# Will this change to a Trainium2 kernel pass its check?

The kernel runs 3 model parts in a row (ditl, mixerb, mamba370) on the 8 cores of one Trainium2 chip. It is written with Tile and Bass and kept as a source tree under src/, which a build step joins into one file. The check builds it, runs it in the instruction-level simulator with the race detector on, and compares the outputs with a reference. The source before the change passes.

## The change

~~~diff
--- a/src/common/kit.py
+++ b/src/common/kit.py
@@ -11,7 +11,7 @@
     k.X = SimpleNamespace(**{n: tc.alloc_semaphore("x_" + n, fresh=True) for n in arrivals})
     return k
 def start_counts(k):
-    return SimpleNamespace(pe=0, act=0, dve=0, pool=0, bank=[(k.PE, 0)] * 8)
+    return SimpleNamespace(pe=0, act=0, dve=0, pool=0, bank=[(k.PE, 0)] * 8, rs=[0] * 8)
 def f32(k, b, n=512, p=128):
     return k.banks[:p, b, :n]
 def bf16(k, b, n=1024, p=128):
--- a/src/common/ownernorm.py
+++ b/src/common/ownernorm.py
@@ -5,24 +5,26 @@
     k.pool.wait_ge(k.DVE, c.dve)
     k.pool.tensor_scalar(sums[:, 2:3], sums[:, 0:1], -1.0, None, ALU.mult).then_inc(k.POOL, 1)
     c.act, c.pool = c.act + 1, c.pool + 1
+    c.squared = (c.act, c.pool)
 def stats(k, c, sums, var, rs, fold, bank):
     n, p = sums.shape[0], k.pe
     ps = f32(k, bank, 3, n)
     p.wait_ge(*c.bank[bank])
     p.matmul(ps, lhsT=k.t.epsr[:, 0:n], rhs=k.t.epsr[:, 128:131], start=True, stop=False)
-    p.wait_ge(k.ACT, c.act)
-    p.wait_ge(k.POOL, c.pool)
+    p.wait_ge(k.ACT, c.squared[0])
+    p.wait_ge(k.POOL, c.squared[1])
     p.matmul(ps, lhsT=fold, rhs=sums, start=False, stop=True).then_inc(k.PE, 1)
     k.dve.wait_ge(k.PE, c.pe + 1)
     k.dve.tensor_scalar(var, ps[:, 2:3], ps[:, 0:1], ps[:, 1:2], ALU.mult, ALU.add).then_inc(k.DVE, 1)
     k.pool.wait_ge(k.DVE, c.dve + 1)
     k.pool.tensor_tensor(rs, var, k.t.mhalf[:n, 0:1], ALU.pow).then_inc(k.POOL, 1)
     c.dve, c.pe, c.pool = c.dve + 1, c.pe + 1, c.pool + 1
+    c.rs[bank] = c.pool
 def scaled(k, c, x, rs, gain, shift, mid, out, bank):
     v, d0, n = k.dve, c.dve, x.shape[0]
     v.scalar_tensor_tensor(mid, x, f32(k, bank, 1, n), gain, ALU.subtract, ALU.mult).then_inc(k.DVE, 1)
     v.wait_ge(k.DVE, d0 + 1)
-    v.wait_ge(k.POOL, c.pool)
+    v.wait_ge(k.POOL, c.rs[bank])
     v.scalar_tensor_tensor(out, mid, rs, shift, ALU.mult, ALU.add).then_inc(k.DVE, 1)
     c.dve = d0 + 2
     c.bank[bank] = (k.DVE, d0 + 1)
--- a/src/ditl/attention.py
+++ b/src/ditl/attention.py
@@ -68,42 +68,58 @@
     c.pe, c.act, c.dve = p0 + 8, a0 + 4 + extra, d0 + 12
     c.bank[0:4] = [(k.ACT, a0 + e_at[u]) for u in range(4)]
     c.bank[4], c.bank[7], c.bank[6] = (k.DVE, d0 + C_AT[2]), (k.DVE, d0 + C_AT[3]), (k.DVE, d0 + 12)
-def tile(k, c, half, i):
+def heads(i):
+    return [(n, 2 * i + n, slice(64 * n, 64 * n + 64)) for n in range(2)]
+def tile_scores(k, c, half, i):
     t, p, v, p0, a0, d0 = k.t, k.pe, k.dve, c.pe, c.act, c.dve
-    g = lambda n: getattr(t, n + str(half))
-    us = (2 * i, 2 * i + 1)
-    s, hs = slice(2 * i, 2 * i + 2), lambda u: slice(u % 2 * 64, u % 2 * 64 + 64)
+    mx, sm = getattr(t, f"mx{half}"), getattr(t, f"sm{half}")
     p.wait_ge(k.DVE, c.qT)
     q0 = half * 256 + i * 128
-    for n, u in enumerate(us):
+    for n, u, hs in heads(i):
         p.wait_ge(*c.bank[n])
-        p.matmul(f32(k, n), lhsT=t.qT[hs(u), q0:q0 + 128], rhs=t.kT[hs(u), :], start=True, stop=True).then_inc(k.PE, 1)
+        p.matmul(f32(k, n), lhsT=t.qT[hs, q0:q0 + 128], rhs=t.kT[hs, :], start=True, stop=True).then_inc(k.PE, 1)
         v.wait_ge(k.PE, p0 + 1 + n)
-        v.tensor_reduce(g("mx")[:, u:u + 1], f32(k, n), AX.X, ALU.max, negate=True).then_inc(k.DVE, 1)
+        v.tensor_reduce(mx[:, u:u + 1], f32(k, n), AX.X, ALU.max, negate=True).then_inc(k.DVE, 1)
         k.act.wait_ge(k.DVE, d0 + 1 + n)
-        k.act.activation(t.pr[:, u, :], f32(k, n), ACT.Exp, bias=g("mx")[:, u:u + 1], accum_out=g("sm")[:, u:u + 1]).then_inc(k.ACT, 1)
-    for n, u in enumerate(us):
-        p.wait_ge(k.ACT, a0 + 1 + n)
-        p.wait_ge(*c.bank[T_BANK[n]])
+        k.act.activation(t.pr[:, u, :], f32(k, n), ACT.Exp, bias=mx[:, u:u + 1], accum_out=sm[:, u:u + 1]).then_inc(k.ACT, 1)
+        c.bank[n] = (k.ACT, a0 + 1 + n)
+    c.pe, c.act, c.dve = p0 + 2, a0 + 2, d0 + 2
+    c.tile_e = a0 + 1
+def tile_transposes(k, c, i):
+    for n, u, _ in heads(i):
+        k.pe.wait_ge(k.ACT, c.tile_e + n)
+        k.pe.wait_ge(*c.bank[T_BANK[n]])
         for kt in range(4):
-            mm = p.transpose(bf16(k, T_BANK[n])[:, kt * 128:kt * 128 + 128], t.pr[:, u, kt * 128:kt * 128 + 128], t.id[:])
+            mm = k.pe.transpose(bf16(k, T_BANK[n])[:, kt * 128:kt * 128 + 128], k.t.pr[:, u, kt * 128:kt * 128 + 128], k.t.id[:])
         mm.then_inc(k.PE, 1)
-        v.wait_ge(k.PE, p0 + 3 + n)
-        v.tensor_copy(t.pT[:, n].rearrange("p t c -> p (t c)"), bf16(k, T_BANK[n], 512)).then_inc(k.DVE, 1)
+    c.tile_t = c.pe + 1
+    c.pe += 2
+def tile_copies(k, c):
+    for n in range(2):
+        k.dve.wait_ge(k.PE, c.tile_t + n)
+        k.dve.tensor_copy(k.t.pT[:, n].rearrange("p t c -> p (t c)"), bf16(k, T_BANK[n], 512)).then_inc(k.DVE, 1)
+        c.bank[T_BANK[n]] = (k.DVE, c.dve + 1 + n)
+    c.tile_c = c.dve + 1
+    c.dve += 2
+def tile_results(k, c, half, i):
+    t, p, v, d0 = k.t, k.pe, k.dve, c.dve
+    g = lambda n: getattr(t, n + str(half))
+    s = slice(2 * i, 2 * i + 2)
     p.wait_ge(*c.bank[6])
-    for n, u in enumerate(us):
-        p.wait_ge(k.DVE, d0 + 3 + n)
+    for n, u, hs in heads(i):
+        p.wait_ge(k.DVE, c.tile_c + n)
         for kt in range(4):
-            mm = p.matmul(f32(k, 6)[:, n * 64:n * 64 + 64], lhsT=t.pT[:, n, kt, :], rhs=t.val[:, kt, hs(u)], start=kt == 0, stop=kt == 3)
+            mm = p.matmul(f32(k, 6)[:, n * 64:n * 64 + 64], lhsT=t.pT[:, n, kt, :], rhs=t.val[:, kt, hs], start=kt == 0, stop=kt == 3)
         mm.then_inc(k.PE, 1)
-    v.wait_ge(k.ACT, a0 + 2)
+    c.pe += 2
+    v.wait_ge(k.ACT, c.tile_e + 1)
     v.reciprocal(g("rc")[:, s], g("sm")[:, s]).then_inc(k.DVE, 1)
-    v.wait_ge(k.DVE, d0 + 5)
-    v.wait_ge(k.PE, p0 + 6)
+    v.wait_ge(k.DVE, d0 + 1)
+    v.wait_ge(k.PE, c.pe)
     v.tensor_tensor(g("mix")[:, i, :].rearrange("p (h e) -> p h e", h=2), f32(k, 6)[:, 0:128].rearrange("p (h e) -> p h e", h=2),
                     g("rc")[:, s].unsqueeze(2).to_broadcast([128, 2, 64]), ALU.mult).then_inc(k.DVE, 1)
-    c.pe, c.act, c.dve = p0 + 6, a0 + 2, d0 + 6
-    c.bank[0], c.bank[1], c.bank[4], c.bank[7], c.bank[6] = (k.ACT, a0 + 1), (k.ACT, a0 + 2), (k.DVE, d0 + 3), (k.DVE, d0 + 4), (k.DVE, d0 + 6)
-    k.pool.wait_ge(k.DVE, d0 + 6)
+    c.dve = d0 + 2
+    c.bank[6] = (k.DVE, c.dve)
+    k.pool.wait_ge(k.DVE, c.dve)
     exchange.scatter_tile(k, g("mixR")[:, i, :], g("mix")[:, i, :], getattr(k.X, f"mix{half}{'ab'[i]}"))
 
--- a/src/ditl/config.py
+++ b/src/ditl/config.py
@@ -4,8 +4,8 @@
 COND, BMA = 0, 8
 BQ, BK, BUP, BO, BDN, BMB = 0, 1, 2, 6, 14, 22
 GATE1, SHIFT2, SCALE2, GATE2 = 0, 8, 16, 24
-L_COND, L_X, L_VB, L_WMA, L_WK, L_WQ, L_PICK, L_WV, L_WMB, L_WO, L_WUP, L_WDN = 0, (1, 2, 5, 6), 3, 4, 7, 8, 9, 10, 11, 12, 13, 14
-ON_ACT = 4
+L_COND, L_X, L_WMA, L_WK, L_WQ, L_VB, L_PICK, L_WV, L_WMB, L_WO, L_WUP, L_WDN = 0, (1, 2, 4, 5), 3, 6, 7, 8, 9, 10, 11, 12, 13, 14
+ON_ACT = 3
 END = 15
 def rows(src, n=None):
     return src.rearrange("(n p) -> n p", p=128)
@@ -20,12 +20,12 @@
         [(t.vrowA[0:8, :], rows(g("cond")[0, :]))],
         x[0],
         x[1],
-        vec + [(t.bv[:], rows(g("b_v")))],
         [(t.wmA[:], wm[:, :, bass.ds(pid * 256, 256)]), (t.vrowA2[:], rows(g("b_mod")[bass.ds(pid * 256, 256)]))],
         x[2],
         x[3],
         [(t.wk[:], chunks(g("w_k")))],
         [(t.wq[:], chunks(g("w_q")))],
+        vec + [(t.bv[:], rows(g("b_v")))],
         [(t.pick[:, 16:32], t.id[:, bass.ds(pid * 16, 16)])],
         [(t.wv[:], chunks(g("w_v")))],
         [(t.wmB[:], wm[:, :, bass.ds(pid * 512 + 2048, 512)]), (t.vrowB2[:], rows(g("b_mod")[bass.ds(pid * 512 + 2048, 512)]))],
--- a/src/ditl/norm2.py
+++ b/src/ditl/norm2.py
@@ -1,10 +1,12 @@
 from src.common import exchange, ownernorm
 from src.common.kit import bf16
 from src.ditl.modulation import SCALE2, SHIFT2
+def statistics(k, c, half, bs):
+    g = lambda n: getattr(k.t, n + str(half))
+    ownernorm.stats(k, c, g("nss")[:], g("nvar")[:], g("nrs")[:], k.t.blk4[:].rearrange("p q b -> p (q b)"), bs)
 def emit(k, c, half, bs, bt):
     t, p = k.t, k.pe
     g = lambda n: getattr(t, n + str(half))
-    ownernorm.stats(k, c, g("nss")[:], g("nvar")[:], g("nrs")[:], t.blk4[:].rearrange("p q b -> p (q b)"), bs)
     ownernorm.scaled(k, c, g("x1")[:], g("nrs")[:], t.mrows[:, SCALE2, :], t.mrows[:, SHIFT2, :], g("h2c")[:], g("h2n")[:], bs)
     p.wait_ge(k.DVE, c.dve)
     p.wait_ge(*c.bank[bt])
--- a/src/mixerb/config.py
+++ b/src/mixerb/config.py
@@ -4,12 +4,12 @@
 BLOCKS = (0, 1)
 BTU, BTD, GC, BC, BUP, PER_BLOCK = 0, 3, 5, 11, 17, 20
 FIRST = before.END
-L_VEC = FIRST
+L_VEC = FIRST + 2
 END = FIRST + 7
 def l_tok(b):
-    return FIRST + 1 + 3 * b
+    return FIRST + 4 * b
 def l_up(b):
-    return FIRST + 2 + 3 * b
+    return FIRST + 1 + 4 * b
 def l_down(b):
     return FIRST + 3 + 3 * b
 def loads(k):
@@ -28,5 +28,5 @@
             [(getattr(t, f"wcu{b}")[:], chunks(k.ins[f"mixerb_w_c{b}up"]))],
             [(getattr(t, f"wcd{b}")[:], chunks(k.ins[f"mixerb_w_c{b}down"]))],
         ]
-    return [vec] + out
+    return out[:2] + [vec] + out[2:]
 
--- a/src/schedule.py
+++ b/src/schedule.py
@@ -35,7 +35,7 @@
     load(dcfg.L_WUP, dcfg.END)
     k.sp.wait_ge(k.X.h21, ARRIVED)
     k.sp.wait_ge(k.PE, c.mod_read)
-    load(mcfg.L_VEC, mcfg.l_down(0))
+    load(mcfg.FIRST, mcfg.l_down(0))
     k.sp.wait_ge(k.X.th0, ARRIVED)
     load(mcfg.l_down(0), len(bundles))
     ditl_back(k, c)
@@ -61,69 +61,83 @@
     norm1.stats_on_act(k, c, 0)
     norm1.stats(k, c, 1)
     g = c.pool
+    norm1.stats(k, c, 2)
     mod.product(k, c, t.wmA, 2, dcfg.L_WMA, 4)
     at = c.pe
     mod.columns(k, c, dcfg.L_WMA, t.vrowA2[:], t.vcolA[:, 8:10], 5)
     k.dve.wait_ge(k.DVE, c.dve)
     mod.send(k, c, t.mineA, t.mA, t.vcolA[:, dcfg.BMA:dcfg.BMA + 2], 4, at, k.X.modA)
-    norm1.stats(k, c, 2)
     norm1.scale(k, c, 0, g - 1, ALU.add)
+    warm.spin(k, c, 2, 7)
     norm1.scale(k, c, 1, g)
+    warm.spin(k, c, 2, 7)
     norm1.stats(k, c, 3)
     norm1.scale(k, c, 2, g + 1)
+    warm.spin(k, c, 3, 7)
     norm1.scale(k, c, 3, g + 2)
     mod.columns(k, c, dcfg.L_VB, t.vrowB[:], t.vcolB[:, 0:22], 5)
     c.vcolB = c.dve
-    warm.spin(k, c, 6, 7)
+    warm.spin(k, c, 2, 7)
     norm1.modulate(k, c)
     qkv.keys_and_queries(k, c)
+    mod.product(k, c, t.wmB, 4, dcfg.L_WMB, 7)
+    c.mod_read = c.pe
+    mod.columns(k, c, dcfg.L_WMB, t.vrowB2[:], t.vcolB[:, 22:26], 5)
+    k.dve.wait_ge(k.DVE, c.dve)
+    mod.send(k, c, t.mineB, t.mB, t.vcolB[:, dcfg.BMB:dcfg.BMB + 4], 7, c.mod_read, k.X.modB)
     attention.scores(k, c, 1)
     qkv.values(k, c)
-    mod.product(k, c, t.wmB, 4, dcfg.L_WMB, 7)
-    c.mod_read = c.pe
-    mod.columns(k, c, dcfg.L_WMB, t.vrowB2[:], t.vcolB[:, 22:26], 4)
-    k.dve.wait_ge(k.DVE, c.dve)
-    mod.send(k, c, t.mineB, t.mB, t.vcolB[:, dcfg.BMB:dcfg.BMB + 4], 7, c.mod_read, k.X.modB)
     attention.weigh(k, c, 1, qkv.copy_values)
 def ditl_back(k, c):
     bfold.constants(k, c)
     oproj.own_rows(k, c, 1, 3)
     own = c.pe
+    mod.gathered(k, c)
     qkv.queries(k, c)
-    mod.gathered(k, c)
     mod.along_rows(k, c, mod.GATE1, 2)
     rows1 = (k.ACT, c.act)
     oproj.prepare(k, c, 1, 3, own, rows1)
     mod.along_rows(k, c, mod.SCALE2, 5)
-    attention.tile(k, c, 0, 0)
+    attention.tile_scores(k, c, 0, 0)
+    warm.spin(k, c, 3, 7)
     oproj.emit(k, c, 1, 5, 3)
-    norm2.emit(k, c, 1, 4, 7)
-    attention.tile(k, c, 0, 1)
+    attention.tile_transposes(k, c, 0)
+    norm2.statistics(k, c, 1, 2)
+    norm2.emit(k, c, 1, 2, 5)
+    attention.tile_copies(k, c)
     oproj.own_rows(k, c, 0, 3)
     oproj.prepare(k, c, 0, 3, c.pe, rows1)
-    mlp.up(k, c, 1, (0, 1))
+    mod.along_rows(k, c, mod.GATE2, 2)
+    c.rows2 = (k.ACT, c.act)
+    attention.tile_results(k, c, 0, 0)
+    attention.tile_scores(k, c, 0, 1)
+    finish.prepare(k, c, 1)
+    warm.spin(k, c, 6, 5)
+    mlp.up(k, c, 1, (2, 3))
     hid = c.hid
-    mlp.down(k, c, 1, 0, hid, (2, 3))
+    attention.tile_transposes(k, c, 1)
+    attention.tile_copies(k, c)
+    mlp.down(k, c, 1, 0, hid, (0, 1))
+    attention.tile_results(k, c, 0, 1)
     mlp.down(k, c, 1, 1, hid, (4, 5))
-    mod.along_rows(k, c, mod.GATE2, 7)
-    c.rows2 = (k.ACT, c.act)
-    finish.prepare(k, c, 1)
     mfold.columns(k, c, 6)
     mfold.token_rows(k, c, 0, 2)
-    warm.spin(k, c, 2, 7)
+    oproj.emit(k, c, 0, 7, 6)
     finish.emit(k, c, 1, 1)
     finish.send(k, c, 1)
 def mixer(k, c):
     t = k.t
     x, sums, full, arrival = t.y01[:96, :], t.yss1[:96, :], t.y0f1, k.X.y01
     for b in mcfg.BLOCKS:
+        if b == 0:
+            norm2.statistics(k, c, 0, 2)
         token_norm.emit(k, c, b, x, sums, 3)
         if b == 0:
-            oproj.emit(k, c, 0, 7, 6)
-            norm2.emit(k, c, 0, 4, 7)
+            norm2.emit(k, c, 0, 2, 7)
             finish.prepare(k, c, 0)
             mfold.bias(k, c, 0, 5)
             mfold.gain(k, c, 0)
+            warm.spin(k, c, 6, 0)
         else:
             mlp.down(k, c, 0, 0, c.hid0, (2, 3))
             bfold.vectors(k, c, 3)
~~~

## Review

The diff reorders loads, splits attention.tile and norm2, and rebinds PSUM banks, but no source has been printed yet. This look asks in what order src/schedule.py issues the loads, the engine work and the semaphore gates before the change.

~~~text
$ cat -n src/schedule.py | sed -n '1,80p'
1	from src.common import setup, stream, warm
2	from src.common.arena import end_of
3	from src.common.exchange import ARRIVED
4	from src.common.kit import ALU, start_counts
5	from src.ditl import attention, config as dcfg, finish, mlp, modulation as mod, norm1, norm2, oproj, plan as dplan, qkv
6	from src.mamba370 import config as bcfg, conv, decay, fold as bfold, gate, link, mix, out as bout, plan as bplan, rms
7	from src.mixerb import channel_mlp, channel_norm, config as mcfg, fold as mfold, plan as mplan, token_mix, token_norm
8	RA = (0, dplan.MODULATION)
9	RL = (0, bplan.LATE)
10	RT = (6144, mplan.ROWS)
11	R0 = (end_of(RA), setup.REGION + dplan.WEIGHTS + dplan.SMALL)
12	R1 = (end_of(R0), dplan.EARLY)
13	RM = (end_of(R0), mplan.ACTS)
14	R2 = (max(end_of(R1), end_of(RM)), dplan.of_half(1) + dplan.of_half(0))
15	R3 = (end_of(R2), dplan.RESULT + mplan.WEIGHTS + bplan.WEIGHTS)
16	RB = (R2[0], bplan.ACTS)
17	REGIONS = [RA, RL, RT, R0, R1, RM, R2, R3, RB]
18	ARRIVALS = ["modA", "modB", "mix1a", "mix1b", "mix0a", "mix0b", "h21", "h20", "rs1a", "rs1b", "rs0a", "rs0b", "y01", "y00",
19	            "th0", "th1", "c0a", "c0b", "c1a", "c1b", "xn0", "xn1", "xT", "ba", "bb", "y2"]
20	def emit(k):
21	    c = start_counts(k)
22	    c.wcu = [0, 0]
23	    t = k.t
24	    pid = k.sp.partition_id()
25	    bundles = dcfg.loads(k, pid) + mcfg.loads(k) + bcfg.loads(k, pid)
26	    k.at = stream.table([len(b) for b in bundles])
27	    load = lambda a, b: stream.issue(k, k.sp, bundles, a, b)
28	    stream.issue(k, k.act, bundles, 0, dcfg.ON_ACT)
29	    load(dcfg.ON_ACT, dcfg.L_PICK)
30	    ditl_front(k, c)
31	    k.sp.wait_ge(k.DVE, c.ident)
32	    k.sp.wait_ge(k.X.modA, ARRIVED)
33	    load(dcfg.L_PICK, dcfg.L_WUP)
34	    k.sp.wait_ge(k.X.mix1b, ARRIVED)
35	    load(dcfg.L_WUP, dcfg.END)
36	    k.sp.wait_ge(k.X.h21, ARRIVED)
37	    k.sp.wait_ge(k.PE, c.mod_read)
38	    load(mcfg.L_VEC, mcfg.l_down(0))
39	    k.sp.wait_ge(k.X.th0, ARRIVED)
40	    load(mcfg.l_down(0), len(bundles))
41	    ditl_back(k, c)
42	    x = mixer(k, c)
43	    mamba(k, c, x)
44	    e = k.pool
45	    for n in ("y01", "y00", "xn1", "y2"):
46	        e.wait_ge(getattr(k.X, n), ARRIVED)
47	    e.wait_ge(k.sent, 16 * len(ARRIVALS))
48	    e.wait_ge(k.DVE, c.dve)
49	    e.wait_ge(k.ACT, c.act)
50	    e.wait_ge(k.PE, c.pe)
51	    e.nop().then_inc(k.end, 1)
52	    stored = {"y0f1": "y01", "y0f0": "y00", "y1f": "xn1", "y2f": "y2"}
53	    done = {(getattr(k.X, x), ARRIVED): [getattr(t, n)[:]] for n, x in stored.items()}
54	    done[(k.end, 1)] = [getattr(t, n)[:] for n in vars(t) if n not in stored] + [k.banks[:]]
55	    return done
56	def ditl_front(k, c):
57	    t = k.t
58	    setup.first(k, c)
59	    setup.rest(k, c)
60	    mod.silu_cond(k, c)
61	    norm1.stats_on_act(k, c, 0)
62	    norm1.stats(k, c, 1)
63	    g = c.pool
64	    mod.product(k, c, t.wmA, 2, dcfg.L_WMA, 4)
65	    at = c.pe
66	    mod.columns(k, c, dcfg.L_WMA, t.vrowA2[:], t.vcolA[:, 8:10], 5)
67	    k.dve.wait_ge(k.DVE, c.dve)
68	    mod.send(k, c, t.mineA, t.mA, t.vcolA[:, dcfg.BMA:dcfg.BMA + 2], 4, at, k.X.modA)
69	    norm1.stats(k, c, 2)
70	    norm1.scale(k, c, 0, g - 1, ALU.add)
71	    norm1.scale(k, c, 1, g)
72	    norm1.stats(k, c, 3)
73	    norm1.scale(k, c, 2, g + 1)
74	    norm1.scale(k, c, 3, g + 2)
75	    mod.columns(k, c, dcfg.L_VB, t.vrowB[:], t.vcolB[:, 0:22], 5)
76	    c.vcolB = c.dve
77	    warm.spin(k, c, 6, 7)
78	    norm1.modulate(k, c)
79	    qkv.keys_and_queries(k, c)
80	    attention.scores(k, c, 1)
~~~

The diff splits attention.tile. This look asks how attention.py records counts and banks, and which banks its slices leave for the next user.

~~~text
$ cat -n src/ditl/attention.py | sed -n '1,80p'
1	from src.common import exchange
2	from src.common.kit import ACT, ALU, AX, bf16, f32
3	T_AT, A_AT = (1, 2, 4, 6), (3, 5, 7, 8)
4	M_AT, C_AT, X_AT = (1, 2, 3, 5), (4, 6, 9, 10), (8, 12)
5	T_BANK = (4, 7)
6	def scores(k, c, half):
7	    t, p = k.t, k.pe
8	    p.wait_ge(k.ACT, c.kT)
9	    p.wait_ge(k.DVE, c.qT)
10	    for u in range(4):
11	        i, hs = u // 2, slice(u % 2 * 64, u % 2 * 64 + 64)
12	        q0 = half * 256 + i * 128
13	        p.wait_ge(*c.bank[u])
14	        p.matmul(f32(k, u), lhsT=t.qT[hs, q0:q0 + 128], rhs=t.kT[hs, :], start=True, stop=True).then_inc(k.PE, 1)
15	    c.pe += 4
16	    c.scores = c.pe - 3
17	def weigh(k, c, half, between=None):
18	    t, p, v, p0, a0, d0 = k.t, k.pe, k.dve, c.pe, c.act, c.dve
19	    g = lambda n: getattr(t, n + str(half))
20	    mx, sm, rc, mix, pr, pT = *(g(n) for n in ("mx", "sm", "rc", "mix")), t.pr, t.pT
21	    def maximum(u):
22	        v.wait_ge(k.PE, c.scores + u)
23	        v.tensor_reduce(mx[:, u:u + 1], f32(k, u), AX.X, ALU.max, negate=True).then_inc(k.DVE, 1)
24	    def exponential(u):
25	        k.act.wait_ge(k.DVE, d0 + M_AT[u])
26	        k.act.activation(pr[:, u, :], f32(k, u), ACT.Exp, bias=mx[:, u:u + 1], accum_out=sm[:, u:u + 1]).then_inc(k.ACT, 1)
27	    def transposed(u):
28	        p.wait_ge(k.ACT, a0 + e_at[u])
29	        p.wait_ge(*(c.bank[T_BANK[u]] if u < 2 else (k.DVE, d0 + C_AT[u - 2])))
30	        for kt in range(4):
31	            mm = p.transpose(bf16(k, T_BANK[u % 2])[:, kt * 128:kt * 128 + 128], pr[:, u, kt * 128:kt * 128 + 128], t.id[:])
32	        mm.then_inc(k.PE, 1)
33	    def copied(u):
34	        v.wait_ge(k.PE, p0 + T_AT[u])
35	        if u >= 2:
36	            v.wait_ge(k.PE, p0 + A_AT[u - 2])
37	        v.tensor_copy(pT[:, u % 2].rearrange("p t c -> p (t c)"), bf16(k, T_BANK[u % 2], 512)).then_inc(k.DVE, 1)
38	    def result(u):
39	        if u == 0:
40	            p.wait_ge(k.ACT, c.val)
41	            p.wait_ge(*c.bank[6])
42	        p.wait_ge(k.DVE, d0 + C_AT[u])
43	        if u == 2:
44	            p.wait_ge(k.DVE, d0 + X_AT[0])
45	        hs = slice(u % 2 * 64, u % 2 * 64 + 64)
46	        for kt in range(4):
47	            mm = p.matmul(f32(k, 6)[:, u * 64:u * 64 + 64], lhsT=pT[:, u % 2, kt, :], rhs=t.val[:, kt, hs], start=kt == 0, stop=kt == 3)
48	        mm.then_inc(k.PE, 1)
49	    def normalized(i):
50	        s = slice(2 * i, 2 * i + 2)
51	        v.wait_ge(k.ACT, a0 + e_at[2 * i + 1])
52	        v.reciprocal(rc[:, s], sm[:, s]).then_inc(k.DVE, 1)
53	        v.wait_ge(k.DVE, d0 + X_AT[i] - 1)
54	        v.wait_ge(k.PE, p0 + A_AT[2 * i + 1])
55	        v.tensor_tensor(mix[:, i, :].rearrange("p (h e) -> p h e", h=2), f32(k, 6)[:, i * 128:i * 128 + 128].rearrange("p (h e) -> p h e", h=2),
56	                        rc[:, s].unsqueeze(2).to_broadcast([128, 2, 64]), ALU.mult).then_inc(k.DVE, 1)
57	        k.pool.wait_ge(k.DVE, d0 + X_AT[i])
58	        exchange.scatter_tile(k, g("mixR")[:, i, :], mix[:, i, :], getattr(k.X, f"mix{half}{'ab'[i]}"))
59	    extra = int(between is not None)
60	    e_at = (1, 2, 3 + extra, 4 + extra)
61	    exponential(0), exponential(1)
62	    if between:
63	        c.act = a0 + 2
64	        between(k, c)
65	    exponential(2), exponential(3)
66	    maximum(0), maximum(1), maximum(2), copied(0), maximum(3), copied(1), normalized(0), copied(2), copied(3), normalized(1)
67	    transposed(0), transposed(1), result(0), transposed(2), result(1), transposed(3), result(2), result(3)
68	    c.pe, c.act, c.dve = p0 + 8, a0 + 4 + extra, d0 + 12
69	    c.bank[0:4] = [(k.ACT, a0 + e_at[u]) for u in range(4)]
70	    c.bank[4], c.bank[7], c.bank[6] = (k.DVE, d0 + C_AT[2]), (k.DVE, d0 + C_AT[3]), (k.DVE, d0 + 12)
71	def tile(k, c, half, i):
72	    t, p, v, p0, a0, d0 = k.t, k.pe, k.dve, c.pe, c.act, c.dve
73	    g = lambda n: getattr(t, n + str(half))
74	    us = (2 * i, 2 * i + 1)
75	    s, hs = slice(2 * i, 2 * i + 2), lambda u: slice(u % 2 * 64, u % 2 * 64 + 64)
76	    p.wait_ge(k.DVE, c.qT)
77	    q0 = half * 256 + i * 128
78	    for n, u in enumerate(us):
79	        p.wait_ge(*c.bank[n])
80	        p.matmul(f32(k, n), lhsT=t.qT[hs(u), q0:q0 + 128], rhs=t.kT[hs(u), :], start=True, stop=True).then_inc(k.PE, 1)
~~~

Lines 71 to 80 show the old tile entry; the split defers the bank 4 and 7 records, and the diff puts warm.spin on bank 7 between score and transpose. This look asks how warm.spin treats its bank record and counts.

~~~text
$ cat -n src/common/warm.py | sed -n '1,6p'
1	from src.common.kit import f32
2	def spin(k, c, n, bank):
3	    k.pe.wait_ge(*c.bank[bank])
4	    k.pe.wait_ge(k.DVE, c.ident)
5	    for _ in range(n):
6	        k.pe.matmul(f32(k, bank), lhsT=k.t.id[:], rhs=k.t.ones[:].unsqueeze(1).to_broadcast([128, 4, 128]), start=True, stop=True)
~~~

warm.spin lines 3 to 6 wait on a bank record and c.ident and raise no count. The diff moves the owner-side sums across the exchange gates, so this look asks where src/ditl/oproj.py waits, which banks it records and which counts it takes.

~~~text
$ cat -n src/ditl/oproj.py | sed -n '1,49p'
1	from src.common import exchange, ownernorm
2	from src.common.kit import ALU, bf16, f32
3	from src.common.stream import wait
4	from src.ditl import config as cfg
5	from src.ditl.modulation import GATE1, GATE1_BIAS
6	def own_rows(k, c, half, bank):
7	    t, p = k.t, k.pe
8	    wait(k, p, cfg.L_PICK)
9	    p.wait_ge(k.DVE, c.blank)
10	    p.wait_ge(*c.bank[bank])
11	    for n in cfg.L_X:
12	        wait(k, p, n)
13	    for i in range(2):
14	        for q in range(4):
15	            mm = p.matmul(k.banks[32 * q:32 * q + 32, bank, :256], lhsT=t.pick[:, 16 - 16 * i:48 - 16 * i], rhs=t.x[:, 2 * half + i, q * 256:q * 256 + 256], start=i == 0, stop=i == 1)
16	    mm.then_inc(k.PE, 1)
17	    c.pe += 1
18	def prepare(k, c, half, bank, at, rows):
19	    t, v = k.t, k.dve
20	    v.wait_ge(k.PE, at)
21	    v.wait_ge(*rows)
22	    v.tensor_tensor(getattr(t, f"xb{half}")[:], f32(k, bank, 256), t.mrows[:, GATE1_BIAS, :], ALU.add).then_inc(k.DVE, 1)
23	    c.dve += 1
24	    c.bank[bank] = (k.DVE, c.dve)
25	def emit(k, c, half, bt, bo):
26	    t, p, v, p0, a0, d0 = k.t, k.pe, k.dve, c.pe, c.act, c.dve
27	    g = lambda n: getattr(t, n + str(half))
28	    p.wait_ge(*c.bank[bt])
29	    for i in range(2):
30	        p.wait_ge(getattr(k.X, f"mix{half}{'ab'[i]}"), exchange.ARRIVED)
31	        if i == 1:
32	            p.wait_ge(k.ACT, a0 + 1)
33	        p.transpose(bf16(k, bt)[:, i * 128:i * 128 + 128], g("mixR")[:, i, :], t.id[:]).then_inc(k.PE, 1)
34	        k.act.wait_ge(k.PE, p0 + 1 + i)
35	        k.act.copy(g("mixT")[:, :, 16 * i:16 * i + 16], bf16(k, bt)[:, i * 128:i * 128 + 128].rearrange("p (r a) -> p r a", a=16)).then_inc(k.ACT, 1)
36	    wait(k, p, cfg.L_WO)
37	    p.wait_ge(k.ACT, a0 + 2)
38	    p.wait_ge(*c.bank[bo])
39	    for r in range(8):
40	        for q in range(4):
41	            mm = p.matmul(k.banks[32 * q:32 * q + 32, bo, :256], lhsT=g("mixT")[:, r, :], rhs=t.wo[:, r, q * 256:q * 256 + 256], start=r == 0, stop=r == 7)
42	    mm.then_inc(k.PE, 1)
43	    v.wait_ge(k.PE, p0 + 3)
44	    v.tensor_tensor(g("x1")[:], f32(k, bo, 256), t.mrows[:, GATE1, :], ALU.mult).then_inc(k.DVE, 1)
45	    v.wait_ge(k.DVE, d0 + 1)
46	    v.scalar_tensor_tensor(g("x1")[:], g("x1")[:], 1.0, g("xb")[:], ALU.mult, ALU.add, accum_out=g("nss")[:, 0:1]).then_inc(k.DVE, 1)
47	    c.pe, c.act, c.dve = p0 + 3, a0 + 2, d0 + 2
48	    ownernorm.squares(k, c, g("x1")[:], g("nss"), g("nsq")[:])
49	    c.bank[bt], c.bank[bo] = (k.ACT, a0 + 2), (k.DVE, d0 + 1)
~~~

oproj.emit line 48 calls squares and line 49 records banks. The diff renumbers loads and lowers ON_ACT; this look asks how stream.py maps bundles to semaphores.

~~~text
$ cat -n src/common/stream.py | sed -n '1,20p'
1	RING = 14
2	def open_ring(k):
3	    return [k.tc.alloc_semaphore(f"ld{i}") for i in range(RING)]
4	def table(sizes):
5	    total, out = [0] * RING, []
6	    for n, m in enumerate(sizes):
7	        total[n % RING] += 16 * m
8	        out.append((n % RING, total[n % RING]))
9	    return out
10	def issue(k, queue, bundles, first, last):
11	    for n in range(first, last):
12	        slot, value = k.at[n]
13	        mine = 16 * len(bundles[n])
14	        if value > mine:
15	            queue.wait_ge(k.ld[slot], value - mine)
16	        for dst, src in bundles[n]:
17	            queue.dma_start(out=dst, in_=src).then_inc(k.ld[slot], 16)
18	def wait(k, engine, n):
19	    slot, value = k.at[n]
20	    engine.wait_ge(k.ld[slot], value)
~~~

Stream lines 1 to 20 answer the mapping: bundle n takes slot n modulo 14, and issue waits for the slot's earlier bundles. This look asks which tiles each bundle of src/ditl/config.py fills, in what list order, against the new L_ numbers.

~~~text
$ cat -n src/ditl/config.py | sed -n '1,35p'
1	import concourse.bass as bass
2	EPS = 1e-6
3	TILES = (2, 3, 0, 1)
4	COND, BMA = 0, 8
5	BQ, BK, BUP, BO, BDN, BMB = 0, 1, 2, 6, 14, 22
6	GATE1, SHIFT2, SCALE2, GATE2 = 0, 8, 16, 24
7	L_COND, L_X, L_VB, L_WMA, L_WK, L_WQ, L_PICK, L_WV, L_WMB, L_WO, L_WUP, L_WDN = 0, (1, 2, 5, 6), 3, 4, 7, 8, 9, 10, 11, 12, 13, 14
8	ON_ACT = 4
9	END = 15
10	def rows(src, n=None):
11	    return src.rearrange("(n p) -> n p", p=128)
12	def chunks(src):
13	    return src.rearrange("(k p) c -> p k c", p=128)
14	def loads(k, pid):
15	    t, g = k.t, lambda n: k.ins["ditl_" + n]
16	    wm = chunks(g("w_mod"))
17	    x = [[(t.x[:, tt, :], g("x")[tt * 128:tt * 128 + 128, :])] for tt in TILES]
18	    vec = [(t.vrowB[at:at + n, :], rows(g(name))) for at, n, name in ((BQ, 1, "b_q"), (BK, 1, "b_k"), (BUP, 4, "b_up"), (BO, 8, "b_o"), (BDN, 8, "b_down"))]
19	    return [
20	        [(t.vrowA[0:8, :], rows(g("cond")[0, :]))],
21	        x[0],
22	        x[1],
23	        vec + [(t.bv[:], rows(g("b_v")))],
24	        [(t.wmA[:], wm[:, :, bass.ds(pid * 256, 256)]), (t.vrowA2[:], rows(g("b_mod")[bass.ds(pid * 256, 256)]))],
25	        x[2],
26	        x[3],
27	        [(t.wk[:], chunks(g("w_k")))],
28	        [(t.wq[:], chunks(g("w_q")))],
29	        [(t.pick[:, 16:32], t.id[:, bass.ds(pid * 16, 16)])],
30	        [(t.wv[:], chunks(g("w_v")))],
31	        [(t.wmB[:], wm[:, :, bass.ds(pid * 512 + 2048, 512)]), (t.vrowB2[:], rows(g("b_mod")[bass.ds(pid * 512 + 2048, 512)]))],
32	        [(t.wo[:], chunks(g("w_o")))],
33	        [(t.wup[:], chunks(g("w_up")))],
34	        [(t.wdn[:], chunks(g("w_down")))],
35	    ]
~~~

Stream lines 7 to 14 tie the wait values to list position, so list order must match the names. This look asks how src/mixerb/config.py orders its bundles and whether the new l_tok, l_up, l_down and L_VEC numbers fit.

~~~text
$ cat -n src/mixerb/config.py | sed -n '1,31p'
1	from src.ditl import config as before
2	from src.ditl.config import chunks, rows
3	EPS = 1e-6
4	BLOCKS = (0, 1)
5	BTU, BTD, GC, BC, BUP, PER_BLOCK = 0, 3, 5, 11, 17, 20
6	FIRST = before.END
7	L_VEC = FIRST
8	END = FIRST + 7
9	def l_tok(b):
10	    return FIRST + 1 + 3 * b
11	def l_up(b):
12	    return FIRST + 2 + 3 * b
13	def l_down(b):
14	    return FIRST + 3 + 3 * b
15	def loads(k):
16	    t = k.t
17	    vec, out = [], []
18	    for b in BLOCKS:
19	        g = lambda n: k.ins[f"mixerb_{n}{b}"]
20	        r = PER_BLOCK * b
21	        for at, n, src in ((BTU, 3, g("b_tu")), (BTD, 2, g("b_td")), (GC, 6, g("g_c")), (BC, 6, g("b_c")), (BUP, 3, k.ins[f"mixerb_b_c{b}up"])):
22	            vec.append((t.vrowM[r + at:r + at + n, :], rows(src)))
23	        row = lambda src: src.rearrange("(o c) -> o c", o=1)
24	        vec += [(t.trow[:, 2 * b, :], row(g("g_t"))), (t.trow[:, 2 * b + 1, :], row(g("b_t")))]
25	        vec.append((getattr(t, f"bcd{b}")[:], k.ins[f"mixerb_b_c{b}down"].rearrange("(o c) -> o c", o=1)))
26	        out += [
27	            [(getattr(t, f"wtu{b}")[:], chunks(g("w_tu"))), (getattr(t, f"wtd{b}")[:], chunks(g("w_td")))],
28	            [(getattr(t, f"wcu{b}")[:], chunks(k.ins[f"mixerb_w_c{b}up"]))],
29	            [(getattr(t, f"wcd{b}")[:], chunks(k.ins[f"mixerb_w_c{b}down"]))],
30	        ]
31	    return [vec] + out
~~~

The configs answer the numbering: the ditl list and l_tok, l_up, l_down agree with the new names, and the new first load range holds the same three bundles. Hazards now open: bank records skipped by warm.spin, banks 2 and 5 in norm2, c.squared overwritten by other squares, and the exchange waits. The diff changes the counts of three waits in ownernorm.py, two in stats and one in scaled, and adds the records c.squared and c.rs; this look asks what squares, stats and scaled each wait on in full, beyond the context lines of the diff.

~~~text
$ cat -n src/common/ownernorm.py | sed -n '1,28p'
1	from src.common.kit import ACT, ALU, f32
2	def squares(k, c, x, sums, scratch):
3	    k.act.wait_ge(k.DVE, c.dve)
4	    k.act.activation(scratch, x, ACT.Square, accum_out=sums[:, 1:2]).then_inc(k.ACT, 1)
5	    k.pool.wait_ge(k.DVE, c.dve)
6	    k.pool.tensor_scalar(sums[:, 2:3], sums[:, 0:1], -1.0, None, ALU.mult).then_inc(k.POOL, 1)
7	    c.act, c.pool = c.act + 1, c.pool + 1
8	def stats(k, c, sums, var, rs, fold, bank):
9	    n, p = sums.shape[0], k.pe
10	    ps = f32(k, bank, 3, n)
11	    p.wait_ge(*c.bank[bank])
12	    p.matmul(ps, lhsT=k.t.epsr[:, 0:n], rhs=k.t.epsr[:, 128:131], start=True, stop=False)
13	    p.wait_ge(k.ACT, c.act)
14	    p.wait_ge(k.POOL, c.pool)
15	    p.matmul(ps, lhsT=fold, rhs=sums, start=False, stop=True).then_inc(k.PE, 1)
16	    k.dve.wait_ge(k.PE, c.pe + 1)
17	    k.dve.tensor_scalar(var, ps[:, 2:3], ps[:, 0:1], ps[:, 1:2], ALU.mult, ALU.add).then_inc(k.DVE, 1)
18	    k.pool.wait_ge(k.DVE, c.dve + 1)
19	    k.pool.tensor_tensor(rs, var, k.t.mhalf[:n, 0:1], ALU.pow).then_inc(k.POOL, 1)
20	    c.dve, c.pe, c.pool = c.dve + 1, c.pe + 1, c.pool + 1
21	def scaled(k, c, x, rs, gain, shift, mid, out, bank):
22	    v, d0, n = k.dve, c.dve, x.shape[0]
23	    v.scalar_tensor_tensor(mid, x, f32(k, bank, 1, n), gain, ALU.subtract, ALU.mult).then_inc(k.DVE, 1)
24	    v.wait_ge(k.DVE, d0 + 1)
25	    v.wait_ge(k.POOL, c.pool)
26	    v.scalar_tensor_tensor(out, mid, rs, shift, ALU.mult, ALU.add).then_inc(k.DVE, 1)
27	    c.dve = d0 + 2
28	    c.bank[bank] = (k.DVE, d0 + 1)
~~~

The diff makes c.squared and c.rs the orders that stats and scaled wait on. This look asks which lines over the whole of src/ call squares, stats, scaled and warm.spin, so that each stats can be paired with its squares.

~~~text
$ grep -rnE 'ownernorm\.|ownersum\.|warm\.spin|squares\(|token_norm\.emit|norm2\.' src
src/ditl/norm2.py:7:    ownernorm.stats(k, c, g("nss")[:], g("nvar")[:], g("nrs")[:], t.blk4[:].rearrange("p q b -> p (q b)"), bs)
src/ditl/norm2.py:8:    ownernorm.scaled(k, c, g("x1")[:], g("nrs")[:], t.mrows[:, SCALE2, :], t.mrows[:, SHIFT2, :], g("h2c")[:], g("h2n")[:], bs)
src/ditl/finish.py:13:    ownersum.emit(k, c, g("recv"), [getattr(k.X, f"rs{half}{s}") for s in "ab"], exchange.ARRIVED, 4, bank)
src/ditl/oproj.py:48:    ownernorm.squares(k, c, g("x1")[:], g("nss"), g("nsq")[:])
src/mixerb/token_norm.py:5:    ownernorm.squares(k, c, x, sums, t.tsq[:])
src/mixerb/token_norm.py:6:    ownernorm.stats(k, c, sums, g("tvar")[:], g("trs")[:], t.blk3[:96].rearrange("p q b -> p (q b)"), bank)
src/mixerb/token_norm.py:8:    ownernorm.scaled(k, c, x, g("trs")[:], t.tgb[:, 2 * b, :], t.tgb[:, 2 * b + 1, :], t.tmid[:], t.th[:], bank)
src/schedule.py:77:    warm.spin(k, c, 6, 7)
src/schedule.py:100:    norm2.emit(k, c, 1, 4, 7)
src/schedule.py:113:    warm.spin(k, c, 2, 7)
src/schedule.py:120:        token_norm.emit(k, c, b, x, sums, 3)
src/schedule.py:123:            norm2.emit(k, c, 0, 4, 7)
src/schedule.py:132:            warm.spin(k, c, 4, 0)
src/schedule.py:161:    warm.spin(k, c, 8, 0)
src/schedule.py:189:    mix.squares(k, c, 7)
src/schedule.py:191:    warm.spin(k, c, 4, 3)
src/common/ownernorm.py:2:def squares(k, c, x, sums, scratch):
src/mamba370/mix.py:21:def squares(k, c, bank):
src/mamba370/out.py:39:    ownersum.emit(k, c, t.brecv, arrivals, exchange.ARRIVED, 4, bank)
~~~

The grep showed squares calls at oproj 48 and token_norm 5 only beside mix.squares, so c.squared pairs correctly. The diff gives mlp.up the banks 2 and 3 and mlp.down the banks 0 and 1, next to finish.emit on bank 1. This look asks how mlp.py records and waits for its banks and tiles.

~~~text
$ cat -n src/ditl/mlp.py | sed -n '1,42p'
1	from src.common import exchange
2	from src.common.kit import ACT, f32
3	from src.common.stream import wait
4	from src.ditl import config as cfg
5	def up(k, c, half, banks):
6	    t, p, p0, a0 = k.t, k.pe, c.pe, c.act
7	    h2, hid = getattr(t, f"h2{half}"), getattr(t, f"hid{half}")
8	    wait(k, p, cfg.L_WUP)
9	    p.wait_ge(getattr(k.X, f"h2{half}"), exchange.ARRIVED)
10	    for m in range(4):
11	        b = banks[m % 2]
12	        p.wait_ge(*(c.bank[b] if m < 2 else (k.ACT, a0 + m - 1)))
13	        for j in range(8):
14	            mm = p.matmul(f32(k, b, 256), lhsT=t.wup[:, j, m * 128:m * 128 + 128], rhs=h2[:, :, j * 32:j * 32 + 32], start=j == 0, stop=j == 7)
15	        mm.then_inc(k.PE, 1)
16	        k.act.wait_ge(k.PE, p0 + 1 + m)
17	        k.act.activation(hid[:, m].rearrange("p i (r a) -> p r i a", a=16), f32(k, b, 256).rearrange("p (r i a) -> p r i a", r=8, i=2),
18	                         ACT.Gelu_apprx_tanh, bias=t.vcolB[:, cfg.BUP + m:cfg.BUP + m + 1]).then_inc(k.ACT, 1)
19	    c.pe, c.act = p0 + 4, a0 + 4
20	    c.hid = a0 + 1
21	    c.bank[banks[0]], c.bank[banks[1]] = (k.ACT, a0 + 3), (k.ACT, a0 + 4)
22	def down(k, c, half, i, hid, banks):
23	    t, p, p0 = k.t, k.pe, c.pe
24	    g = lambda n: getattr(t, n + str(half))
25	    wait(k, p, cfg.L_WDN)
26	    for b in banks:
27	        p.wait_ge(*c.bank[b])
28	    for m in range(4):
29	        p.wait_ge(k.ACT, hid + m)
30	        for n, b in enumerate(banks):
31	            mm = p.matmul(f32(k, b), lhsT=g("hid")[:, m, i, :], rhs=t.wdn[:, m, n * 512:n * 512 + 512], start=m == 0, stop=m == 3)
32	            if m == 3:
33	                mm.then_inc(k.PE, 1)
34	    k.act.wait_ge(k.PE, p0 + 1)
35	    k.act.copy(g("part")[:, i, 0:512], f32(k, banks[0])).then_inc(k.ACT, 1)
36	    k.dve.wait_ge(k.PE, p0 + 2)
37	    k.dve.tensor_copy(g("part")[:, i, 512:1024], f32(k, banks[1])).then_inc(k.DVE, 1)
38	    c.pe, c.act, c.dve = p0 + 2, c.act + 1, c.dve + 1
39	    c.bank[banks[0]], c.bank[banks[1]] = (k.ACT, c.act), (k.DVE, c.dve)
40	    k.pool.wait_ge(k.ACT, c.act)
41	    k.pool.wait_ge(k.DVE, c.dve)
42	    exchange.scatter_tile(k, g("recv")[:, i, :], g("part")[:, i, :], getattr(k.X, f"rs{half}{'ab'[i]}"))
~~~

The mlp lines show that it records its banks: mlp.down(1, 0) closes banks 0 and 1, and finish.emit takes bank 1 after it. Still open is bank 2 between statistics(0) and norm2.emit(0). This look asks what token_norm.emit does between them.

~~~text
$ cat -n src/mixerb/token_norm.py | sed -n '1,10p'
1	from src.common import exchange, ownernorm
2	def emit(k, c, b, x, sums, bank):
3	    t = k.t
4	    g = lambda n: getattr(t, n + str(b))
5	    ownernorm.squares(k, c, x, sums, t.tsq[:])
6	    ownernorm.stats(k, c, sums, g("tvar")[:], g("trs")[:], t.blk3[:96].rearrange("p q b -> p (q b)"), bank)
7	    k.dve.wait_ge(k.ACT, c.tgb)
8	    ownernorm.scaled(k, c, x, g("trs")[:], t.tgb[:, 2 * b, :], t.tgb[:, 2 * b + 1, :], t.tmid[:], t.th[:], bank)
9	    k.pool.wait_ge(k.DVE, c.dve)
10	    exchange.spread_rows(k, t.hA[:], t.th[:], getattr(k.X, f"th{b}"))
~~~

token_norm lines 5 to 10 use bank 3 only through its argument, so bank 2 stays untouched. finish.emit(1, 1) follows oproj.emit(0, 7, 6) in the new order. This look asks what ownersum.emit waits for and how it counts the engine PE.

~~~text
$ cat -n src/common/ownersum.py | sed -n '1,14p'
1	from src.common.kit import f32
2	def emit(k, c, recv, arrivals, value, quarters, bank, bias=None):
3	    p = k.pe
4	    p.wait_ge(*c.bank[bank])
5	    out = lambda q: k.banks[32 * q:32 * q + 32, bank, :256]
6	    if bias is not None:
7	        for q in range(quarters):
8	            k.pe.matmul(out(q), lhsT=k.t.ones[0:1, 0:32], rhs=bias[0:1, q * 256:q * 256 + 256], start=True, stop=False)
9	    for i in range(2):
10	        p.wait_ge(arrivals[i], value)
11	        for q in range(quarters):
12	            mm = p.matmul(out(q), lhsT=k.t.sel[:, 16 - 16 * i:48 - 16 * i], rhs=recv[:, i, q * 256:q * 256 + 256], start=i == 0 and bias is None, stop=i == 1)
13	    mm.then_inc(k.PE, 1)
14	    c.pe += 1
~~~

finish.emit on bank 1 waits for its record. Channel_norm.py and the bfold calls were not read.

## Verdict

1. The change renumbers loads, splits attention.tile and norm2, moves wmB's product, finish.prepare(1) and oproj.emit(0), adds spins, and makes stats wait on c.squared and scaled on c.rs.
2. Loads: stream.py lines 7 to 14 tie waits to list position. Both new lists match their names; the gated range holds the same three bundles, still behind mod_read.
3. Statistics: squares is called at oproj 48 and token_norm 5. Statistics(0) keeps oproj's counts since finish.emit calls no squares. Bank 2 stays unrecorded until scaled, but token_norm touches bank 3 alone.
4. Banks: tile_transposes leaves 4 and 7 unrecorded until tile_copies; norm2 uses 2 and 5 between them. Scores record 0 and 1 before mlp.down; finish.emit on bank 1 waits for its record. Spins wait on records and on c.ident.
5. pT: tile_results(0, 0) precedes the second transposes on PE, whose count DVE awaits before copying.
6. Blocking, the weightiest risk: oproj.emit(0) now waits for mix0a and mix0b ahead of finish.emit(1), but both sends are emitted earlier, so no cycle appears. SP's h21 and th0 gates precede no load that their senders need.
7. Open: channel_norm.py and bfold were not read; their call positions are unchanged, so a failure there is weighed as unlikely.

Forecast: passes.

## The check

~~~text
tile_stack_ditl_mixerb_mamba370.py: 37 modules, 1636 lines
Relative error of output 0 in the simulator: 2.310e-03
Relative error of output 1 in the simulator: 5.220e-03
Relative error of output 2 in the simulator: 6.862e-03
1 passed
~~~

## What the pass rests on

The check passed with relative errors of 2.310e-03, 5.220e-03 and 6.862e-03, so no hazard fired in that run. For the first tile, the split of attention.tile leaves three other steps between the copies into pT and the PE reads of it. Does the pass rest on the PE wait for c.tile_c in tile_results?

In attention.py, tile_copies has DVE write pT and tile_results has PE read pT, with own_rows, prepare and along_rows(GATE2) between them for the first tile. Among the waits of own_rows and along_rows are bank records of DVE steps emitted before those copies, and bank 6 holds an older record. The wait for c.tile_c + n is therefore what orders the PE read after the DVE write. Without it the race detector should report a data race on pT between the DVE copy and the PE matmul.

~~~diff
--- a/src/ditl/attention.py
+++ b/src/ditl/attention.py
@@ -107,7 +107,6 @@
     s = slice(2 * i, 2 * i + 2)
     p.wait_ge(*c.bank[6])
     for n, u, hs in heads(i):
-        p.wait_ge(k.DVE, c.tile_c + n)
         for kt in range(4):
             mm = p.matmul(f32(k, 6)[:, n * 64:n * 64 + 64], lhsT=t.pT[:, n, kt, :], rhs=t.val[:, kt, hs], start=kt == 0, stop=kt == 3)
         mm.then_inc(k.PE, 1)
~~~

The kernel should build, and the simulator likely stops with a RaceCondition on pT between the DVE tensor_copy of tile_copies and the PE matmul of tile_results, with no deadlock.

~~~text
tile_stack_ditl_mixerb_mamba370.py: 37 modules, 1635 lines
E   concourse.bass_interp.WorkerRaceCondition: Worker process crashed during simulation: 1 (exit code 1), 2 (exit code 1), 3 (exit code 1), 4 (exit code 1), 5 (exit code 1), 6 (exit code 1), 7 (exit code 1), 8 (exit code 1)
E   Worker 1 raised bass_rust.RaceCondition: Single-core race (core 0)
E   READ(timed_kernel/pT_147) without proper synchronization with prior op WRITE(timed_kernel/pT_147) which is DVE instruction #82, but this READ is only synchronized with DVE instructions through #81.
E   Prior Instruction I-1002 : DVE TensorCopy wait:S[count_pe]>=35 out=[dt.bfloat16@timed_kernel/pT_147_set:[[1024, 128], [1, 512]]] in=[dt.bfloat16@banks_set+4096:[[8192, 128], [1, 512]]]  update:S[count_dve]++1 layer=timed_kernel
E   Current Instruction I-1060 :  PE Matmult wait:S[count_dve]>=73 out=[dt.float32@banks_set+3072:[[4096, 128], [1, 64]]] in=[dt.bfloat16@timed_kernel/val_145_set:[[512, 128], [1, 64]], dt.bfloat16@timed_kernel/pT_147_set:[[1024, 128], [1, 128]]] start_tensor_calc=True stop_tensor_calc=False tile_size=(128, 128) tile_position=(0, 0)  layer=timed_kernel
E   Prior WRITE AP: PhysicalAccessPattern(ap=[[1024, 128], [1, 512]], offset=0, dtype=dt.bfloat16, dynamic_ap_info=None, memref='timed_kernel/pT_147', memsetref='timed_kernel/pT_147_set', shape_register=None, bass_ap=None)
E   Current READ AP: PhysicalAccessPattern(ap=[[1024, 128], [1, 128]], offset=0, dtype=dt.bfloat16, dynamic_ap_info=None, memref='timed_kernel/pT_147', memsetref='timed_kernel/pT_147_set', shape_register=None, bass_ap=None)
E   Shadow view of prior WRITE:396
E   Shadow view of current READ:398
E   Prior Instruction Traceback:
E     File "test_sim_stack_ditl_mixerb_mamba370.py", line 1161, in test_tile_stack_ditl_mixerb_mamba370
E       _rtest()
E     File "test_sim_stack_ditl_mixerb_mamba370.py", line 867, in test_tile_stack_ditl_mixerb_mamba370
E       _ret = tile_stack_ditl_mixerb_mamba370_kernel(tc, ins, outs)
E     File "src/main.py:28, in tile_stack_ditl_mixerb_mamba370_kernel
E       done.update(schedule__emit(k))
E     File "src/schedule.py:41, in schedule__emit
E       schedule__ditl_back(k, c)
E     File "src/schedule.py:107, in schedule__ditl_back
E       ditl_attention__tile_copies(k, c)
E     File "src/ditl/attention.py:100, in ditl_attention__tile_copies
E       k.dve.tensor_copy(k.t.pT[:, n].rearrange("p t c -> p (t c)"), common_kit__bf16(k, ditl_attention__T_BANK[n], 512)).then_inc(k.DVE, 1)
E   Current Instruction Traceback:
E     File "test_sim_stack_ditl_mixerb_mamba370.py", line 1161, in test_tile_stack_ditl_mixerb_mamba370
E       _rtest()
E     File "test_sim_stack_ditl_mixerb_mamba370.py", line 867, in test_tile_stack_ditl_mixerb_mamba370
E       _ret = tile_stack_ditl_mixerb_mamba370_kernel(tc, ins, outs)
E     File "src/main.py:28, in tile_stack_ditl_mixerb_mamba370_kernel
E       done.update(schedule__emit(k))
E     File "src/schedule.py:41, in schedule__emit
E       schedule__ditl_back(k, c)
E     File "src/schedule.py:112, in schedule__ditl_back
E       ditl_attention__tile_results(k, c, 0, 0)
E     File "src/ditl/attention.py:111, in ditl_attention__tile_results
E       mm = p.matmul(common_kit__f32(k, 6)[:, n * 64:n * 64 + 64], lhsT=t.pT[:, n, kt, :], rhs=t.val[:, kt, hs], start=kt == 0, stop=kt == 3)
E   caused by RuntimeError: in instruction I-1060: OpDebugInfo(OpDebugInfoData { op_name: None, tensorizer_id: None, filename: Some("tile_stack_ditl_mixerb_mamba370.py"), lineno: Some(250), bass_funcname: Some("ditl_attention__tile_results"), kernel_name: Some("test_tile_stack_ditl_mixerb_mamba370:timed_kernel"), 
E   (The other workers' errors are in this exception's `raised`, and on stderr.)
1 failed
~~~

## Why

In src/ditl/attention.py the change splits the old tile: tile_copies has DVE write pT and saves the first copy's count in c.tile_c, and tile_results has PE wait for c.tile_c + n before its matmul reads pT. With that wait the check passed. With it removed, the race detector reported RaceCondition on pT for the first tile: the copy was DVE instruction 82, while the PE read was synchronized with DVE only through 81. The two runs differ in this wait alone; they do not isolate the bank records, the renumbered loads, c.squared, c.rs or the moved sends.

In these runs, PE's read of pT after DVE's copy held where PE waited for that copy's own DVE count, and failed where PE's remaining waits stopped one DVE instruction short of it.

Read before the verdict: src/schedule.py:1-80, src/ditl/attention.py:1-80, src/common/warm.py:1-6, src/ditl/oproj.py:1-49, src/common/stream.py:1-20, src/ditl/config.py:1-35, src/mixerb/config.py:1-31, src/common/ownernorm.py:1-28, src/ditl/mlp.py:1-42, src/mixerb/token_norm.py:1-10, src/common/ownersum.py:1-14.
